# Will this change to a Trainium2 kernel pass its check?

The kernel runs 3 model parts in a row (lintf, moonenc, read2) on the 8 cores of one Trainium2 chip. It is written with Tile and Bass and kept as a source tree under src/, which a build step joins into one file. The check builds it, runs it in the instruction-level simulator with the race detector on, and compares the outputs with a reference. The source before the change passes.

## The change

~~~diff
--- a/src/common/arena.py
+++ b/src/common/arena.py
@@ -23,8 +23,8 @@
     "lintf.finish": (0, 1),
     "moon.norm": (7, 5), "moon.k_q": (0, 2), "moon.v": (4, 5), "moon.heads": (3, 6),
     "moon.scores": (0, 1),
-    "moon.rows": 4, "moon.by_token": 5, "moon.weights": (5, 6, 7),
-    "moon.values": (0, 2), "moon.mix": (1, 3),
+    "moon.rows": 4, "moon.by_token": 7, "moon.weights": (5, 6),
+    "moon.mix": (7, 0, 2),
     "moon.project": 0, "moon.up": (1, 2, 3), "moon.down": 4,
     "read.enter": 0, "read.gate": 0, "read.roots": (1, 5), "read.hid": 2, "read.down": (3, 4),
     "read.logits": (0, 1, 2, 3), "read.flip": (4, 5), "read.out": (6, 7), "read.merge": (0, 4),
--- a/src/moonenc/attend.py
+++ b/src/moonenc/attend.py
@@ -5,53 +5,40 @@
     done = {}
     with k.tc.tile_critical(name=f"moon_attend{l}", done=done):
         touch(k.nc.vector, t.qB, t.nm, t.mix, t.inv)
-        touch(k.nc.scalar, t.V, t.pT, t.qB, t.mixT)
+        touch(k.nc.scalar, t.V, t.pT, t.mixT)
         touch(k.nc.gpsimd, t.kB, t.vB)
         scores.order_queries(k, t)
         scores.order(k, t)
         warm.inline(k, 4, idle)
         tensor(k, t)
-        for i in range(6):
-            scores.maximum(k, t, i)
-        scores.keep(k, t, 1)
-        for c in range(2):
-            weigh.divide(k, t, c)
+        vector(k, t)
         scalar(k, t)
         finish(k, t, done)
         whole(done)
 def tensor(k, t):
-    for i in range(4):
-        scores.multiply(k, t, i)
-    weigh.flip_values(k, t)
-    scores.flip(k, t, 0)
-    scores.multiply(k, t, 4)
-    weigh.multiply(k, t, 0)
-    weigh.multiply(k, t, 1)
-    scores.multiply(k, t, 5)
-    for n in range(2, 5):
-        weigh.multiply(k, t, n)
-    scores.flip(k, t, 1)
-    for n in range(5, 9):
-        weigh.multiply(k, t, n)
-        if n >= 6:
-            warm.inline(k, 4, 1)
-    weigh.values(k, t, 0)
-    for n in range(9, 12):
-        weigh.multiply(k, t, n)
-        warm.inline(k, 4, 1)
-    weigh.flip(k, t, 0)
-    warm.inline(k, 4, 3)
-    weigh.values(k, t, 1)
-    warm.inline(k, 4, 3)
-    weigh.flip(k, t, 1)
+    order = ("s0 s1 t0 s2 v t1 s3 w0 t2 s4 w1 w2 t3 s5 w3 m0 t4 w4 w5 m1 t5 w6 w7 m2 m3 w8 f0 m4 f1 m5 f2").split()
+    steps = {"s": scores.multiply, "t": scores.flip, "w": weigh.multiply, "m": weigh.values, "f": weigh.flip}
+    for step in order:
+        if step == "v":
+            weigh.flip_values(k, t)
+        else:
+            steps[step[0]](k, t, int(step[1:]))
+def vector(k, t):
+    for i in range(7):
+        if i < 6:
+            scores.maximum(k, t, i)
+        if i:
+            scores.keep(k, t, i - 1)
+    for g in range(3):
+        weigh.divide(k, t, g)
 def scalar(k, t):
     weigh.keep_values(k, t)
-    scores.keep(k, t, 0)
-    for n in range(12):
+    for n in range(weigh.COUNT):
         weigh.exp(k, t, n)
-    weigh.keep(k, t, 0)
-    weigh.keep(k, t, 1)
+    for g in range(3):
+        weigh.keep(k, t, g)
 def finish(k, t, done):
-    counts(done, (k.e0, 1), (k.e1, 2), (k.score, 6), (k.score_d, 6), (k.flip, 5), (k.flip_d, 1), (k.mm, 12), (k.exp, 12), (k.pv, 2), (k.pv_d, 2))
+    counts(done, (k.e0, 1), (k.e1, 2), (k.score, 6), (k.score_d, 6), (k.low, 6), (k.flip, 4), (k.flip_d, 6), (k.mm, weigh.COUNT), (k.exp, weigh.COUNT),
+           (k.pv, 3), (k.pv_d, 3))
     done[(k.flip_a, 4)] = [t.mixT, t.got, t.qB, t.kB, t.vB, t.nm, t.mix, t.inv, t.V, t.pT, k.const.ident, *k.banks]
 
--- a/src/moonenc/enter.py
+++ b/src/moonenc/enter.py
@@ -55,7 +55,7 @@
         touch(k.nc.vector, t.h, t.hT, t.turn, t.hd_k, t.out)
         touch(k.nc.scalar, t.hT, t.hd_k, t.out)
         touch(k.nc.gpsimd, k.norm.root)
-        norm.run(k, t, rows[:, :WIDTH], "moonenc_g_a", l, 0, 0, 0, 8 if beside else 17, beside)
+        norm.run(k, t, rows[:, :WIDTH], "moonenc_g_a", l, 0, 0, 0, 8 if beside else 12, beside)
         norm.ready(k, 0, 0)
         project(k, t, l, 0)
         project(k, t, l, 1)
--- a/src/moonenc/plan.py
+++ b/src/moonenc/plan.py
@@ -12,7 +12,7 @@
             (f"b_dn{l}", "moon", at + 24128, (1, 416), BF),
         ]
     return k.arena.place_all("moon", rows + [
-        ("pT", "live", 0, (128, 2, 6, 384), BF),
+        ("pT", "live", 0, (128, 4608), BF),
         ("turn", "live", 0, (96, 4, 8, 16, 2), F32),
         ("out", "live", 4096, (52, 8, 3, 96), BF),
         ("vB", "live", 4608, (52, 768), BF),
--- a/src/moonenc/scores.py
+++ b/src/moonenc/scores.py
@@ -1,5 +1,5 @@
 from src.common.arena import PSUM
-from src.common import flips, softmax, warm
+from src.common import flips, softmax
 from src.moonenc.config import HALF, HEAD, MAX_ROW
 ROWS = PSUM["moon.rows"]
 def order_queries(k, t):
@@ -11,7 +11,6 @@
     k.nc.tensor.wait_ge(k.e0, 1)
     if i >= 2:
         k.nc.tensor.wait_ge(k.score_d, i - 1)
-    warm.inline(k, 2 * (i % 2), 1)
     for c in range(2):
         out = k.banks[2 * (i % 2) + c][:, 128 * (1 - c):128 * (1 - c) + HALF].rearrange("p (r t) -> p r t", r=4)
         put = k.nc.tensor.matmul(out, t.qB[:, 128 * i:128 * i + 128], t.got[:, 4 * c:4 * c + 4, 0, :], start=True, stop=True)
@@ -19,17 +18,12 @@
 def maximum(k, t, i):
     k.nc.vector.wait_ge(k.score, i + 1)
     softmax.lowest(k, t.nm[:, i:i + 1], k.pairs[PSUM["moon.scores"][i % 2]][:, 128:896]).then_inc(k.score_d, 1)
-def flip(k, t, c):
-    k.nc.tensor.wait_ge(k.score_d, 3 * c + 3)
-    if c:
-        k.nc.tensor.wait_ge(k.flip_a, 2)
-    for j in range(3):
-        i = 3 * c + j
-        put = k.nc.tensor.transpose(k.half(ROWS)[MAX_ROW:MAX_ROW + 1, 128 * j:128 * j + 128], t.nm[:, i:i + 1], k.const.ident[:])
-    put.then_inc(k.flip, 1)
-def keep(k, t, c):
-    engine, event = ((k.nc.scalar, k.flip_a), (k.nc.vector, k.flip_d))[c]
-    row = slice(MAX_ROW, MAX_ROW + 1)
-    engine.wait_ge(k.flip, 2 + c)
-    flips.copy_out(engine, t.qB[row, HALF * c:HALF * c + HALF], k.half(ROWS)[row, :HALF]).then_inc(event, 1)
+def flip(k, t, i):
+    k.nc.tensor.wait_ge(k.score_d, i + 1)
+    k.nc.tensor.wait_ge(k.flip_d, i)
+    k.nc.tensor.transpose(k.half(ROWS)[MAX_ROW:MAX_ROW + 1, 128 * i:128 * i + 128], t.nm[:, i:i + 1], k.const.ident[:]).then_inc(k.low, 1)
+def keep(k, t, i):
+    row, tile = slice(MAX_ROW, MAX_ROW + 1), slice(128 * i, 128 * i + 128)
+    k.nc.vector.wait_ge(k.low, i + 1)
+    flips.copy_out(k.nc.vector, t.qB[row, tile], k.half(ROWS)[row, tile]).then_inc(k.flip_d, 1)
 
--- a/src/moonenc/weigh.py
+++ b/src/moonenc/weigh.py
@@ -1,8 +1,10 @@
 from src.common.arena import PSUM
 from src.common import softmax
 from src.common.products import product
-from src.moonenc.config import HALF, HEAD, SCALE, TILES
-UNITS, BANKS, FLIP_BANKS, V_BANK = PSUM["moon.weights"], PSUM["moon.values"], PSUM["moon.mix"], PSUM["moon.by_token"]
+from src.moonenc.config import HEAD, SCALE, TILES
+UNITS, BANKS, V_BANK = PSUM["moon.weights"], PSUM["moon.mix"], PSUM["moon.by_token"]
+GROUPS = ((0, 1, 2), (3, 4), (5,))
+COUNT = TILES * TILES // 4
 def flip_values(k, t):
     k.nc.tensor.wait_ge(k.e1, 2)
     for j in range(TILES):
@@ -13,34 +15,39 @@
     src = k.half(V_BANK)[:, :HEAD * TILES].rearrange("p (j e) -> p j e", j=TILES)
     k.nc.scalar.copy(t.V[:, :, :HEAD], src).then_inc(k.flip_a, 1)
 def multiply(k, t, n):
-    c, j = n // 6, n % 6
-    k.nc.tensor.wait_ge(*((k.flip_a, 2), (k.flip_d, 1))[c])
+    blocks = [divmod(b, TILES) for b in range(4 * n, 4 * n + 4)]
     k.nc.tensor.wait_ge(k.e1, 1)
-    if n >= 3:
-        k.nc.tensor.wait_ge(k.exp, n - 2)
-    k.nc.tensor.matmul(k.banks[UNITS[n % 3]][:, :HALF], t.kB[:, 128 * j:128 * j + 128], t.qB[:, HALF * c:HALF * c + HALF],
-                       start=True, stop=True).then_inc(k.mm, 1)
+    k.nc.tensor.wait_ge(k.flip_d, blocks[-1][0] + 1)
+    if n >= 2:
+        k.nc.tensor.wait_ge(k.exp, n - 1)
+    for m, (i, j) in enumerate(blocks):
+        put = k.nc.tensor.matmul(k.banks[UNITS[n % 2]][:, 128 * m:128 * m + 128], t.kB[:, 128 * j:128 * j + 128], t.qB[:, 128 * i:128 * i + 128],
+                                 start=True, stop=True)
+    put.then_inc(k.mm, 1)
 def exp(k, t, n):
     k.nc.scalar.wait_ge(k.mm, n + 1)
-    softmax.weights(k, t.pT[:, n // 6, n % 6, :], k.banks[UNITS[n % 3]][:, :HALF], SCALE).then_inc(k.exp, 1)
-def values(k, t, c):
-    k.nc.tensor.wait_ge(k.exp, 6 * c + 6)
-    k.nc.tensor.wait_ge(k.score_d, 6)
-    for j in range(3):
-        steps = [(t.pT[:, c, n, 128 * j:128 * j + 128], t.V[:, n, :]) for n in range(TILES)]
-        put = product(k, k.banks[BANKS[c]][:, 53 * j:53 * j + 53], steps)
-    put.then_inc(k.pv, 1)
-def divide(k, t, c):
-    ps = k.banks[BANKS[c]][:, :159].rearrange("p (j e) -> p j e", j=3)
-    k.nc.vector.wait_ge(k.pv, c + 1)
-    softmax.divided(k, t.mix[:, 3 * c:3 * c + 3, :], ps[:, :, :HEAD], ps[:, :, HEAD], t.inv[:, 3 * c:3 * c + 3], [128, 3, HEAD]).then_inc(k.pv_d, 1)
-def flip(k, t, c):
-    k.nc.tensor.wait_ge(k.pv_d, c + 1)
-    for j in range(3):
-        put = k.nc.tensor.transpose(k.half(FLIP_BANKS[c])[:HEAD, 128 * j:128 * j + 128], t.mix[:, 3 * c + j, :], k.const.ident[:])
+    softmax.weights(k, t.pT[:, 512 * n:512 * n + 512], k.banks[UNITS[n % 2]][:], SCALE).then_inc(k.exp, 1)
+def values(k, t, i):
+    g = next(g for g, tiles in enumerate(GROUPS) if i in tiles)
+    k.nc.tensor.wait_ge(k.exp, (TILES * i + TILES - 1) // 4 + 1)
+    k.nc.tensor.wait_ge(*((k.flip_a, 1), (k.score_d, 5), (k.score_d, 6))[g])
+    at = 53 * (i - GROUPS[g][0])
+    steps = [(t.pT[:, 128 * (TILES * i + j):128 * (TILES * i + j) + 128], t.V[:, j, :]) for j in range(TILES)]
+    put = product(k, k.banks[BANKS[g]][:, at:at + 53], steps)
+    if i == GROUPS[g][-1]:
+        put.then_inc(k.pv, 1)
+def divide(k, t, g):
+    first, count = GROUPS[g][0], len(GROUPS[g])
+    ps = k.banks[BANKS[g]][:, :53 * count].rearrange("p (j e) -> p j e", j=count)
+    k.nc.vector.wait_ge(k.pv, g + 1)
+    softmax.divided(k, t.mix[:, first:first + count, :], ps[:, :, :HEAD], ps[:, :, HEAD], t.inv[:, first:first + count], [128, count, HEAD]).then_inc(k.pv_d, 1)
+def flip(k, t, g):
+    k.nc.tensor.wait_ge(k.pv_d, g + 1)
+    for n, i in enumerate(GROUPS[g]):
+        put = k.nc.tensor.transpose(k.half(BANKS[g])[:HEAD, 128 * n:128 * n + 128], t.mix[:, i, :], k.const.ident[:])
     put.then_inc(k.flip, 1)
-def keep(k, t, c):
-    k.nc.scalar.wait_ge(k.flip, 4 + c)
-    dst = t.mixT[:].rearrange("p s t -> p (s t)")[:, HALF * c:HALF * c + HALF]
-    k.nc.scalar.copy(dst, k.half(FLIP_BANKS[c])[:HEAD, :HALF]).then_inc(k.flip_a, 1)
+def keep(k, t, g):
+    first, width = 128 * GROUPS[g][0], 128 * len(GROUPS[g])
+    k.nc.scalar.wait_ge(k.flip, 2 + g)
+    k.nc.scalar.copy(t.mixT[:].rearrange("p s t -> p (s t)")[:, first:first + width], k.half(BANKS[g])[:HEAD, :width]).then_inc(k.flip_a, 1)
 
~~~

## Review

The diff rewrites the moonenc attention into per-tile score flips and three output groups. This read is to find out how src/moonenc/attend.py stands before the change: which counts the critical section uses.

~~~text
$ cat -n src/moonenc/attend.py | sed -n '1,60p'
1	from src.common import warm
2	from src.common.core import counts, touch, whole
3	from src.moonenc import scores, weigh
4	def run(k, t, l, idle):
5	    done = {}
6	    with k.tc.tile_critical(name=f"moon_attend{l}", done=done):
7	        touch(k.nc.vector, t.qB, t.nm, t.mix, t.inv)
8	        touch(k.nc.scalar, t.V, t.pT, t.qB, t.mixT)
9	        touch(k.nc.gpsimd, t.kB, t.vB)
10	        scores.order_queries(k, t)
11	        scores.order(k, t)
12	        warm.inline(k, 4, idle)
13	        tensor(k, t)
14	        for i in range(6):
15	            scores.maximum(k, t, i)
16	        scores.keep(k, t, 1)
17	        for c in range(2):
18	            weigh.divide(k, t, c)
19	        scalar(k, t)
20	        finish(k, t, done)
21	        whole(done)
22	def tensor(k, t):
23	    for i in range(4):
24	        scores.multiply(k, t, i)
25	    weigh.flip_values(k, t)
26	    scores.flip(k, t, 0)
27	    scores.multiply(k, t, 4)
28	    weigh.multiply(k, t, 0)
29	    weigh.multiply(k, t, 1)
30	    scores.multiply(k, t, 5)
31	    for n in range(2, 5):
32	        weigh.multiply(k, t, n)
33	    scores.flip(k, t, 1)
34	    for n in range(5, 9):
35	        weigh.multiply(k, t, n)
36	        if n >= 6:
37	            warm.inline(k, 4, 1)
38	    weigh.values(k, t, 0)
39	    for n in range(9, 12):
40	        weigh.multiply(k, t, n)
41	        warm.inline(k, 4, 1)
42	    weigh.flip(k, t, 0)
43	    warm.inline(k, 4, 3)
44	    weigh.values(k, t, 1)
45	    warm.inline(k, 4, 3)
46	    weigh.flip(k, t, 1)
47	def scalar(k, t):
48	    weigh.keep_values(k, t)
49	    scores.keep(k, t, 0)
50	    for n in range(12):
51	        weigh.exp(k, t, n)
52	    weigh.keep(k, t, 0)
53	    weigh.keep(k, t, 1)
54	def finish(k, t, done):
55	    counts(done, (k.e0, 1), (k.e1, 2), (k.score, 6), (k.score_d, 6), (k.flip, 5), (k.flip_d, 1), (k.mm, 12), (k.exp, 12), (k.pv, 2), (k.pv_d, 2))
56	    done[(k.flip_a, 4)] = [t.mixT, t.got, t.qB, t.kB, t.vB, t.nm, t.mix, t.inv, t.V, t.pT, k.const.ident, *k.banks]
~~~

The old attend.py counts k.flip to 5, k.flip_d to 1 and k.flip_a to 4 and has no k.low. Whether k.low is an existing semaphore, how src/common/core.py counts and touches, and what banks, pairs and half are, is what this read is to find out.

~~~text
$ cat -n src/common/core.py | sed -n '1,80p'
1	from concourse import mybir
2	from src.common import arena
3	BF, F32 = mybir.dt.bfloat16, mybir.dt.float32
4	Act, Alu, AX = mybir.ActivationFunctionType, mybir.AluOpType, mybir.AxisListType
5	EVENTS = (
6	    "stat", "rsq", "shift", "scaled",
7	    "flip", "flip_a", "flip_d",
8	    "mm", "mm_a", "mm_d",
9	    "low", "exp", "top",
10	    "val", "val_a",
11	    "score", "score_a", "score_d",
12	    "pv", "pv_d", "pv_a",
13	    "e0", "e1", "e2", "e3",
14	)
15	class Core:
16	    def __init__(self, tc):
17	        self.tc, self.nc = tc, tc.nc
18	        nc = self.nc
19	        self.arena = arena.Arena(nc)
20	        self.pairs = [nc.alloc_psum_tensor(f"pair{b}", [128, 1024], F32) for b in range(arena.PAIRED // 2)]
21	        single = [nc.alloc_psum_tensor(f"bank{b}", [128, 512], F32) for b in range(arena.PAIRED, arena.BANKS)]
22	        self.banks = [pair[:, 512 * h:512 * h + 512] for pair in self.pairs for h in range(2)] + [one[:] for one in single]
23	        for name in EVENTS:
24	            setattr(self, name, tc.alloc_semaphore(name))
25	        self.pace = tc.alloc_semaphore("pace")
26	    def half(self, b):
27	        return self.banks[b].bitcast(BF)
28	    def close(self):
29	        self.arena.close()
30	def counts(done, *pairs):
31	    for event, count in pairs:
32	        done.setdefault((event, count), [])
33	def whole(done):
34	    for event, tensors in done.items():
35	        handles = {str(one.name): one for one in (getattr(t, "tensor", t) for t in tensors)}
36	        done[event] = [one[:] for one in handles.values()]
37	def touch(engine, *tensors):
38	    engine.clobber_nop([engine.lower_ap(getattr(t, "tensor", t)[:]) for t in tensors])
~~~

The core.py lines gave the list of named semaphores, with low, exp, pv and flip_d among them, the place of the first banks as halves of the pairs, and the fact that touch emits a clobber on one engine. This read is to find out the whole of src/moonenc/scores.py before the change: MAX_ROW's use, order_queries, order and the score waits.

~~~text
$ cat -n src/moonenc/scores.py | sed -n '1,40p'
1	from src.common.arena import PSUM
2	from src.common import flips, softmax, warm
3	from src.moonenc.config import HALF, HEAD, MAX_ROW
4	ROWS = PSUM["moon.rows"]
5	def order_queries(k, t):
6	    k.nc.vector.tensor_copy(t.qB[:HEAD].rearrange("p (r t) -> p r t", r=8), t.got[:HEAD, :, 1, :]).then_inc(k.e0, 1)
7	def order(k, t):
8	    for dst, n in ((t.kB, 0), (t.vB, 2)):
9	        k.nc.gpsimd.tensor_copy(dst[:HEAD].rearrange("p (r t) -> p r t", r=8), t.got[:HEAD, :, n, :]).then_inc(k.e1, 1)
10	def multiply(k, t, i):
11	    k.nc.tensor.wait_ge(k.e0, 1)
12	    if i >= 2:
13	        k.nc.tensor.wait_ge(k.score_d, i - 1)
14	    warm.inline(k, 2 * (i % 2), 1)
15	    for c in range(2):
16	        out = k.banks[2 * (i % 2) + c][:, 128 * (1 - c):128 * (1 - c) + HALF].rearrange("p (r t) -> p r t", r=4)
17	        put = k.nc.tensor.matmul(out, t.qB[:, 128 * i:128 * i + 128], t.got[:, 4 * c:4 * c + 4, 0, :], start=True, stop=True)
18	    put.then_inc(k.score, 1)
19	def maximum(k, t, i):
20	    k.nc.vector.wait_ge(k.score, i + 1)
21	    softmax.lowest(k, t.nm[:, i:i + 1], k.pairs[PSUM["moon.scores"][i % 2]][:, 128:896]).then_inc(k.score_d, 1)
22	def flip(k, t, c):
23	    k.nc.tensor.wait_ge(k.score_d, 3 * c + 3)
24	    if c:
25	        k.nc.tensor.wait_ge(k.flip_a, 2)
26	    for j in range(3):
27	        i = 3 * c + j
28	        put = k.nc.tensor.transpose(k.half(ROWS)[MAX_ROW:MAX_ROW + 1, 128 * j:128 * j + 128], t.nm[:, i:i + 1], k.const.ident[:])
29	    put.then_inc(k.flip, 1)
30	def keep(k, t, c):
31	    engine, event = ((k.nc.scalar, k.flip_a), (k.nc.vector, k.flip_d))[c]
32	    row = slice(MAX_ROW, MAX_ROW + 1)
33	    engine.wait_ge(k.flip, 2 + c)
34	    flips.copy_out(engine, t.qB[row, HALF * c:HALF * c + HALF], k.half(ROWS)[row, :HALF]).then_inc(event, 1)
~~~

The bank assignment of moon.by_token, moon.weights and moon.mix is changed by the diff. This read is to find out the whole PSUM table in src/common/arena.py.

~~~text
$ cat -n src/common/arena.py | sed -n '1,80p'
1	from concourse import mybir
2	BF, F32 = mybir.dt.bfloat16, mybir.dt.float32
3	SIZE = {BF: 2, F32: 4}
4	REGIONS = {
5	    "const": (0, 6400),
6	    "mail": (6400, 3392),
7	    "moon": (9792, 66560),
8	    "table": (76352, 55296),
9	    "flip": (131648, 55296),
10	    "live": (186944, 25888),
11	}
12	TOTAL = 212832
13	BANKS, PAIRED = 8, 4
14	PSUM = {
15	    "lintf.flip": (0, 1),
16	    "lintf.sums": (5, 6, 7, 5),
17	    "lintf.qkv": (2, 3), "lintf.heads": 5,
18	    "lintf.rows": 4,
19	    "lintf.scores": 6, "lintf.state": 7,
20	    "lintf.mix": (0, 1, 0),
21	    "lintf.project": (0, 1), "lintf.norm2": (2, 3),
22	    "lintf.up": (0, 1, 2, 3, 4, 5, 6, 7), "lintf.down": (0, 1, 2, 3),
23	    "lintf.finish": (0, 1),
24	    "moon.norm": (7, 5), "moon.k_q": (0, 2), "moon.v": (4, 5), "moon.heads": (3, 6),
25	    "moon.scores": (0, 1),
26	    "moon.rows": 4, "moon.by_token": 5, "moon.weights": (5, 6, 7),
27	    "moon.values": (0, 2), "moon.mix": (1, 3),
28	    "moon.project": 0, "moon.up": (1, 2, 3), "moon.down": 4,
29	    "read.enter": 0, "read.gate": 0, "read.roots": (1, 5), "read.hid": 2, "read.down": (3, 4),
30	    "read.logits": (0, 1, 2, 3), "read.flip": (4, 5), "read.out": (6, 7), "read.merge": (0, 4),
31	    "table": (0, 1, 2, 3),
32	    "idle": 6,
33	}
34	class Arena:
35	    def __init__(self, nc):
36	        self.nc, self.base, self.placed = nc, -(-nc.sbuf_base // 32) * 32, {}
37	        self.slab = nc.sbuf_tensor("slab", [128, TOTAL // 4], F32)
38	        self.slab.__enter__()
39	    def close(self):
40	        self.slab.__exit__(None, None, None)
41	    def place(self, name, region, at, shape, dtype):
42	        first, size = REGIONS[region]
43	        need = SIZE[dtype]
44	        for n in shape[1:]:
45	            need *= n
46	        assert at % 32 == 0 and at + need <= size, f"{name}: {at} + {need} bytes in {region} ({size})"
47	        assert name not in self.placed, name
48	        self.placed[name] = self.nc.alloc_sbuf_tensor_at(name, list(shape), dtype, offset=self.base + first + at)
49	        return self.placed[name]
50	    def place_all(self, prefix, rows):
51	        out = type(prefix, (), {})()
52	        for name, region, at, shape, dtype in rows:
53	            setattr(out, name, self.place(f"{prefix}_{name}", region, at, shape, dtype))
54	        return out
~~~

The diff shows pT as a flat 4608 column tile at live offset 0. This read is to find out which tiles of src/moonenc/plan.py lie in the same bytes as pT.

~~~text
$ cat -n src/moonenc/plan.py | sed -n '1,60p'
1	import concourse.bass as bass
2	from src.common.core import BF, F32
3	from src.moonenc.config import KP
4	def place(k):
5	    rows = [(f"w_{n}{l}", "moon", 3328 * j, (KP, 4, 416), BF) for j, n in enumerate("qkv") for l in range(2)]
6	    rows += [(f"w_o{l}", "moon", 9984, (52, 8, 416), BF) for l in range(2)]
7	    for l in range(2):
8	        at = 16640 + 24960 * l
9	        rows += [
10	            (f"w_up{l}", "moon", at, (KP + 1, 4, 1664), BF),
11	            (f"w_dn{l}", "moon", at + 13312, (128, 13, 416), BF),
12	            (f"b_dn{l}", "moon", at + 24128, (1, 416), BF),
13	        ]
14	    return k.arena.place_all("moon", rows + [
15	        ("pT", "live", 0, (128, 2, 6, 384), BF),
16	        ("turn", "live", 0, (96, 4, 8, 16, 2), F32),
17	        ("out", "live", 4096, (52, 8, 3, 96), BF),
18	        ("vB", "live", 4608, (52, 768), BF),
19	        ("gT", "live", 0, (128, 13, 96), BF),
20	        ("got", "live", 17952, (128, 8, 3, 96), BF),
21	        ("kB", "flip", 51200, (128, 768), BF),
22	        ("qB", "flip", 52736, (128, 768), BF),
23	        ("V", "flip", 54304, (128, 6, 53), BF),
24	        ("mix", "live", 9216, (128, 6, 52), BF),
25	        ("mixT", "live", 9856, (52, 8, 96), BF),
26	        ("hd_k", "live", 9216, (96, 8, 52), BF),
27	        ("hd_q", "live", 10048, (96, 8, 52), BF),
28	        ("mixA", "live", 11392, (52, 8, 96), BF),
29	        ("h", "live", 12928, (96, 416), BF),
30	        ("hT", "live", 24896, (128, 4, 96), BF),
31	        ("x", "live", 22848, (96, 416), F32),
32	        ("nm", "live", 24512, (128, 6), BF),
33	        ("inv", "live", 24544, (128, 6), F32),
34	        ("tab", "live", 24576, (96, 2, 16, 2), F32),
35	        ("raw", "live", 24832, (96, 2, 16), BF),
36	        ("y1", "live", 12928, (96, 416), BF),
37	    ])
38	def weight(t, name, l):
39	    return getattr(t, f"{name}{l}")
40	def loads(t, ins, l):
41	    return qkvo_loads(t, ins, l) + mlp_loads(t, ins, l)
42	def qkvo_loads(t, ins, l):
43	    out = []
44	    for n in "kqv":
45	        w = weight(t, f"w_{n}", l)
46	        out.append((w, w[:], ins[f"moonenc_w_{n}"][l].rearrange("(p k) n -> p k n", p=KP)))
47	    w = weight(t, "w_o", l)
48	    return out + [(w, w[:], ins["moonenc_w_o"][l].rearrange("(h e) n -> e h n", h=8))]
49	def mlp_loads(t, ins, l):
50	    up, dn, bd = (weight(t, n, l) for n in ("w_up", "w_dn", "b_dn"))
51	    return [
52	        (up, up[:KP], ins["moonenc_w_up"][l].rearrange("(p k) n -> p k n", p=KP)),
53	        (up, up[KP:, 3, :], ins["moonenc_b_up"][l].rearrange("(o n) -> o n", o=1)),
54	        (dn, dn[:], ins["moonenc_w_down"][l].rearrange("(k p) n -> p k n", p=128)),
55	        (bd, bd[:], ins["moonenc_b_down"][l].rearrange("(o n) -> o n", o=1)),
56	    ]
57	def angle_loads(t, ins, pid):
58	    return [(t.raw, t.raw[16 * i:16 * i + 16, j, :], ins[n][bass.ds(pid * 16 + 128 * i, 16), :])
59	            for j, n in enumerate(("moonenc_cos", "moonenc_sin")) for i in range(6)]
~~~

The diff passes 12 where 17 stood in the norm.run call of src/moonenc/enter.py. This read is to find out the banks of enter.py and how its section ends.

~~~text
$ cat -n src/moonenc/enter.py | sed -n '1,80p'
1	from src.common.arena import PSUM
2	from src.common import flips, norms
3	from src.common.core import Alu, counts, touch, whole
4	from src.common.products import product
5	from src.moonenc import norm
6	from src.moonenc.config import HEAD, HEADS, KP, KT, OWN, TURN, WIDTH
7	from src.moonenc.plan import weight
8	BANKS, V_BANKS, FLIP_BANKS = PSUM["moon.k_q"], PSUM["moon.v"], PSUM["moon.heads"]
9	def project(k, t, l, n):
10	    w = weight(t, ("w_k", "w_q")[n], l)
11	    steps = [(t.hT[:KP, kk, :], w[:, kk, :]) for kk in range(KT)]
12	    product(k, k.banks[BANKS[n]][:OWN, :WIDTH], steps).then_inc(k.mm, 1)
13	def values(k, t, l, g):
14	    w = weight(t, "w_v", l)
15	    for j in range(4):
16	        at = HEAD * (4 * g + j)
17	        steps = [(w[:, kk, at:at + HEAD], t.hT[:KP, kk, :]) for kk in range(KT)]
18	        put = product(k, k.banks[V_BANKS[g]][:HEAD, OWN * j:OWN * j + OWN], steps)
19	    put.then_inc(k.val, 1)
20	def keep_values(k, t, g):
21	    k.nc.scalar.wait_ge(k.val, g + 1)
22	    src = k.banks[V_BANKS[g]][:HEAD, :4 * OWN].rearrange("p (h t) -> p h t", h=4)
23	    k.nc.scalar.copy(t.out[:, 4 * g:4 * g + 4, 2, :], src).then_inc(k.val_a, 1)
24	def turn(k, t, n):
25	    nc, z = k.nc, k.banks[BANKS[n]][:OWN, :WIDTH].rearrange("p (h e) -> p h e", h=HEADS)[:, :, :TURN]
26	    hd, shape = (t.hd_k, t.hd_q)[n], [OWN, HEADS, TURN]
27	    by = [t.turn[:, 2 * n + j].rearrange("p h d e -> p h (d e)") for j in range(2)]
28	    nc.vector.wait_ge(k.mm, 1 + n)
29	    for j in range(2):
30	        table = t.tab[:, j:j + 1].rearrange("p o d e -> p o (d e)").to_broadcast(shape)
31	        put = nc.vector.tensor_tensor(by[j], z, table, op=Alu.mult)
32	    put.then_inc(k.low, 1)
33	    nc.vector.drain()
34	    cos, sin = t.turn[:, 2 * n], t.turn[:, 2 * n + 1]
35	    out = hd[:, :, :TURN].rearrange("p h (d e) -> p h d e", e=2)
36	    nc.vector.tensor_tensor(out[:, :, :, 0], cos[:, :, :, 0], sin[:, :, :, 1], op=Alu.subtract)
37	    nc.vector.tensor_tensor(out[:, :, :, 1], cos[:, :, :, 1], sin[:, :, :, 0], op=Alu.add).then_inc(k.top, 1)
38	def rest(k, t, n):
39	    z = k.banks[BANKS[n]][:OWN, :WIDTH].rearrange("p (h e) -> p h e", h=HEADS)
40	    k.nc.scalar.wait_ge(k.low, n + 1)
41	    k.nc.scalar.copy((t.hd_k, t.hd_q)[n][:, :, TURN:], z[:, :, TURN:]).then_inc(k.exp, 1)
42	def flip(k, t, n):
43	    hd = (t.hd_k, t.hd_q)[n]
44	    k.nc.tensor.wait_ge(k.top, n + 1)
45	    k.nc.tensor.wait_ge(k.exp, n + 1)
46	    flips.flip(k, FLIP_BANKS[n], [hd[:, h, :] for h in range(HEADS)], OWN).then_inc(k.flip, 1)
47	def keep(k, t, n):
48	    engine, event = ((k.nc.scalar, k.flip_a), (k.nc.vector, k.flip_d))[n]
49	    engine.wait_ge(k.flip, 3 + n)
50	    src = k.half(FLIP_BANKS[n])[:HEAD, :HEADS * OWN].rearrange("p (h t) -> p h t", h=HEADS)
51	    flips.copy_out(engine, t.out[:, :, n, :], src).then_inc(event, 1)
52	def run(k, t, l, rows, beside=None):
53	    done, c, b = {}, k.const, k.banks
54	    with k.tc.tile_critical(name=f"moon_enter{l}", done=done):
55	        touch(k.nc.vector, t.h, t.hT, t.turn, t.hd_k, t.out)
56	        touch(k.nc.scalar, t.hT, t.hd_k, t.out)
57	        touch(k.nc.gpsimd, k.norm.root)
58	        norm.run(k, t, rows[:, :WIDTH], "moonenc_g_a", l, 0, 0, 0, 8 if beside else 17, beside)
59	        norm.ready(k, 0, 0)
60	        project(k, t, l, 0)
61	        project(k, t, l, 1)
62	        values(k, t, l, 0)
63	        turn(k, t, 0)
64	        rest(k, t, 0)
65	        flip(k, t, 0)
66	        values(k, t, l, 1)
67	        turn(k, t, 1)
68	        keep_values(k, t, 0)
69	        keep(k, t, 0)
70	        rest(k, t, 1)
71	        flip(k, t, 1)
72	        keep_values(k, t, 1)
73	        keep(k, t, 1)
74	        more = norms.finish(k, done, 1)
75	        counts(done, (k.flip, 4), (k.flip_a, 2), (k.mm, 2), (k.low, 2), (k.top, 2), (k.exp, 2), (k.val, 2))
76	        done[(k.val_a, 2)] = [t.out, b[3], b[5], b[7]]
77	        done[(k.flip_d, 2)] = [
78	            t.out, rows, t.h, t.hd_k, t.hd_q, t.hT, t.tab, t.turn, weight(t, "w_k", l), weight(t, "w_q", l), weight(t, "w_v", l), c.ident, c.late_f, *b, *more,
79	        ]
80	        if beside:
~~~

The enter.py lines showed k.flip, k.low, k.top and others in counts at the end of the section. This read is to find out how norm.run uses the argument that the change lowers from 17 to 12.

~~~text
$ cat -n src/moonenc/norm.py | sed -n '1,60p'
1	from src.common.arena import PSUM
2	from src.common import constants, flips, norms, warm
3	from src.moonenc.config import EPS, KP, KT, OWN
4	BANKS = PSUM["moon.norm"]
5	def run(k, t, x, gain, l, flipped, left_a, left_d, idle, beside=None):
6	    nc = k.nc
7	    gains = constants.column(k, gain, 4 * l)
8	    norms.stats(k, 0, x, OWN, EPS)
9	    norms.shift(k, 0, OWN)
10	    norms.scale(k, 0, t.h[:], x, OWN, nc.vector)
11	    warm.inline(k, PSUM["idle"], idle)
12	    nc.tensor.wait_ge(k.scaled, 1)
13	    for g in range(2):
14	        nc.tensor.wait_ge((k.flip_a, k.flip_d)[g], (left_a, left_d)[g])
15	        blocks = [t.h[:, n::KT] for n in (2 * g, 2 * g + 1)]
16	        flips.flip(k, BANKS[g], blocks, OWN).then_inc(k.flip, 1)
17	        engine = (nc.scalar, nc.vector)[g]
18	        engine.wait_ge(k.flip, flipped + g + 1)
19	        for j in range(2):
20	            n = 2 * g + j
21	            put = flips.gain_out(engine, t.hT[:KP, n, :], k.half(BANKS[g])[:KP, j * OWN:(j + 1) * OWN], gains[:KP, n:n + 1])
22	        put.then_inc((k.flip_a, k.flip_d)[g], 1)
23	    warm.inline(k, PSUM["idle"], 2)
24	    if beside:
25	        beside.copy()
26	def ready(k, left_a, left_d):
27	    k.nc.tensor.wait_ge(k.flip_a, left_a + 1)
28	    k.nc.tensor.wait_ge(k.flip_d, left_d + 1)
~~~

The scores.py and arena.py lines showed score banks as pairs 0 and 1, so banks 0 to 3, and the row bank 4. This read is to find out how softmax.py forms lowest, weights and divided.

~~~text
$ cat -n src/common/softmax.py | sed -n '1,60p'
1	from src.common.core import Act, Alu, AX
2	def lowest(k, dst, src):
3	    return k.nc.vector.tensor_reduce(dst, src, axis=AX.X, op=Alu.max, negate=True)
4	def highest(k, dst, src):
5	    return k.nc.vector.tensor_reduce(dst, src, axis=AX.X, op=Alu.max)
6	def weights(k, dst, src, scale=1.0, minus=None, total=None):
7	    more = {} if minus is None else {"bias": minus}
8	    return k.nc.scalar.activation(dst, src, Act.Exp, scale=scale, accum_out=total, **more)
9	def divided(k, dst, src, sums, inverse, shape):
10	    nc = k.nc
11	    nc.vector.reciprocal(inverse, sums)
12	    nc.vector.drain()
13	    return nc.vector.tensor_tensor(dst, src, inverse.unsqueeze(len(shape) - 1).to_broadcast(shape), op=Alu.mult)
~~~

The arena.py lines showed moon.rows on bank 4 and idle on bank 6, where moon.weights also lies. This read is to find out what warm.inline issues, on which bank and with which operands.

~~~text
$ cat -n src/common/warm.py | sed -n '1,60p'
1	def inline(k, bank, count, blocks=4):
2	    ident = k.const.ident
3	    wide = ident[:].rearrange("p (o n) -> p o n", o=1).to_broadcast([128, blocks, 128])
4	    for _ in range(count):
5	        k.nc.tensor.matmul(k.banks[bank][:, :128 * blocks].rearrange("p (o n) -> p o n", o=blocks), ident[:], wide, start=True, stop=True)
~~~

The lines of warm.py showed that warm.inline issues its matmuls without a wait of its own and writes the bank it is given: norm.py gives bank 6, attend.py bank 4, and scores.py before the change bank 0 or 2. The plan.py lines put vB at live bytes 4608 to 6144, inside pT at 0 to 9216. This read is to find out in weigh.py whether flip_values signals k.flip after the last vB read, ahead of the first exponential.

~~~text
$ cat -n src/moonenc/weigh.py | sed -n '1,50p'
1	from src.common.arena import PSUM
2	from src.common import softmax
3	from src.common.products import product
4	from src.moonenc.config import HALF, HEAD, SCALE, TILES
5	UNITS, BANKS, FLIP_BANKS, V_BANK = PSUM["moon.weights"], PSUM["moon.values"], PSUM["moon.mix"], PSUM["moon.by_token"]
6	def flip_values(k, t):
7	    k.nc.tensor.wait_ge(k.e1, 2)
8	    for j in range(TILES):
9	        put = k.nc.tensor.transpose(k.half(V_BANK)[:, HEAD * j:HEAD * j + HEAD], t.vB[:, 128 * j:128 * j + 128], k.const.ident[:HEAD, :HEAD])
10	    put.then_inc(k.flip, 1)
11	def keep_values(k, t):
12	    k.nc.scalar.wait_ge(k.flip, 1)
13	    src = k.half(V_BANK)[:, :HEAD * TILES].rearrange("p (j e) -> p j e", j=TILES)
14	    k.nc.scalar.copy(t.V[:, :, :HEAD], src).then_inc(k.flip_a, 1)
15	def multiply(k, t, n):
16	    c, j = n // 6, n % 6
17	    k.nc.tensor.wait_ge(*((k.flip_a, 2), (k.flip_d, 1))[c])
18	    k.nc.tensor.wait_ge(k.e1, 1)
19	    if n >= 3:
20	        k.nc.tensor.wait_ge(k.exp, n - 2)
21	    k.nc.tensor.matmul(k.banks[UNITS[n % 3]][:, :HALF], t.kB[:, 128 * j:128 * j + 128], t.qB[:, HALF * c:HALF * c + HALF],
22	                       start=True, stop=True).then_inc(k.mm, 1)
23	def exp(k, t, n):
24	    k.nc.scalar.wait_ge(k.mm, n + 1)
25	    softmax.weights(k, t.pT[:, n // 6, n % 6, :], k.banks[UNITS[n % 3]][:, :HALF], SCALE).then_inc(k.exp, 1)
26	def values(k, t, c):
27	    k.nc.tensor.wait_ge(k.exp, 6 * c + 6)
28	    k.nc.tensor.wait_ge(k.score_d, 6)
29	    for j in range(3):
30	        steps = [(t.pT[:, c, n, 128 * j:128 * j + 128], t.V[:, n, :]) for n in range(TILES)]
31	        put = product(k, k.banks[BANKS[c]][:, 53 * j:53 * j + 53], steps)
32	    put.then_inc(k.pv, 1)
33	def divide(k, t, c):
34	    ps = k.banks[BANKS[c]][:, :159].rearrange("p (j e) -> p j e", j=3)
35	    k.nc.vector.wait_ge(k.pv, c + 1)
36	    softmax.divided(k, t.mix[:, 3 * c:3 * c + 3, :], ps[:, :, :HEAD], ps[:, :, HEAD], t.inv[:, 3 * c:3 * c + 3], [128, 3, HEAD]).then_inc(k.pv_d, 1)
37	def flip(k, t, c):
38	    k.nc.tensor.wait_ge(k.pv_d, c + 1)
39	    for j in range(3):
40	        put = k.nc.tensor.transpose(k.half(FLIP_BANKS[c])[:HEAD, 128 * j:128 * j + 128], t.mix[:, 3 * c + j, :], k.const.ident[:])
41	    put.then_inc(k.flip, 1)
42	def keep(k, t, c):
43	    k.nc.scalar.wait_ge(k.flip, 4 + c)
44	    dst = t.mixT[:].rearrange("p s t -> p (s t)")[:, HALF * c:HALF * c + HALF]
45	    k.nc.scalar.copy(dst, k.half(FLIP_BANKS[c])[:HEAD, :HALF]).then_inc(k.flip_a, 1)
~~~

The weigh.py lines showed that flip_values signals k.flip after its last read of vB, one k.flip and one k.flip_a increment from the value step, and that the old values step waited for k.exp and k.score_d. This read is to find out what the configuration fixes for HEAD, SCALE and TILES, of which HEAD and TILES enter the new slices.

~~~text
$ cat -n src/moonenc/config.py | sed -n '1,20p'
1	EPS = 1e-5
2	LAYERS = 2
3	OWN, WIDTH = 96, 416
4	KT, KP = 4, 104
5	HEADS, HEAD = 8, 52
6	TURN = 32
7	SCALE = 0.138675049
8	TOKENS, TILES, HALF = 768, 6, 384
9	MAX_ROW = 64
10	GROUPS = ((0, 5), (5, 10), (10, 13))
~~~

The config.py lines gave HEAD 52, TILES 6, MAX_ROW 64. Each block is tile i, key j at pT column 128 times (6i+j), with 9 groups of 4. The open question is whether the changed kernel passes the check.

## Verdict

1. The change flips each score maximum separately, packs four weight blocks per matmul group, and splits the output into three groups.
2. Row bank 4: flip i waits flip_d i, so vector's copy of tile i-1 precedes the next write. Weights wait for flip_d of their last tile; block 4n+3 gives tiles 0,1,1,2,3,3,4,5,5.
3. Banks 5 and 6: group n waits exp n-1, so group n-2 was read.
4. Bank 7: values wait flip_a 1 after V is copied; output flips wait pv_d 1. Bank 0 waits score_d 5 (maximum 4), bank 2 score_d 6 (maximum 5); their flips wait pv_d 2 and 3.
5. pT stays 4608*2 = 9216 bytes, ending where mix starts. vB (4608 to 6144) lies inside it, but scalar waits k.flip 1 after PE's last vB read. Values for tile i wait exp (6i+5)//4+1.
6. Deadlock weighs most. Vector takes maximum i, then keep i-1; PE's s(i+1) precedes t(i), so every wait has its producer ahead. keep_values needs v, before w0.
7. Counts match: flip 1+3, flip_a 1+3, low 6, flip_d 6, mm and exp 9, pv 3.
8. Scalar no longer writes qB, so its touch is not needed; 12 for 17 drops warm matmuls without waits.

Forecast: passes.

## The check

~~~text
tile_stack_lintf_moonenc_read2.py: 46 modules, 1946 lines
Relative error of output 0 in the simulator: 2.978e-03
Relative error of output 1 in the simulator: 3.471e-03
Relative error of output 2 in the simulator: 1.013e-02
1 passed
~~~

## What the pass rests on

The check answered the question: the changed kernel passes, with relative errors 2.978e-03, 3.471e-03 and 1.013e-02. Steps m0 and m3 also stand behind k.exp or k.score_d waits, so their own waits likely matter less. This patch is to find out whether the wait on k.flip_d in scores.flip alone orders tensor's writes with vector's reads of bank 4.

The wait for k.flip_d at i in scores.flip holds tensor's transpose of maximum i until vector has copied maximum i-1 out of bank 4. The two touch different columns, but the same bank and the same quadrant, at partition 64. Without it, t1 waits for score_d 2, which maximum 1 gives, while keep 0 stands behind maximum 1 on vector; s2 and v before t1 wait for nothing later. Nothing then orders t1's write with keep 0's read, so the race detector should report a PsumBankConflict.

~~~diff
--- a/src/moonenc/scores.py
+++ b/src/moonenc/scores.py
@@ -20,7 +20,6 @@
     softmax.lowest(k, t.nm[:, i:i + 1], k.pairs[PSUM["moon.scores"][i % 2]][:, 128:896]).then_inc(k.score_d, 1)
 def flip(k, t, i):
     k.nc.tensor.wait_ge(k.score_d, i + 1)
-    k.nc.tensor.wait_ge(k.flip_d, i)
     k.nc.tensor.transpose(k.half(ROWS)[MAX_ROW:MAX_ROW + 1, 128 * i:128 * i + 128], t.nm[:, i:i + 1], k.const.ident[:]).then_inc(k.low, 1)
 def keep(k, t, i):
     row, tile = slice(MAX_ROW, MAX_ROW + 1), slice(128 * i, 128 * i + 128)
~~~

The build should succeed and the simulator should stop with a PsumBankConflict on bank 4 between tensor's transpose in scores.flip and vector's copy of the maximum row in scores.keep, likely in the first moonenc attention; no deadlock is likely.

~~~text
tile_stack_lintf_moonenc_read2.py: 46 modules, 1945 lines
E   concourse.bass_interp.WorkerRaceCondition: Worker process crashed during simulation: 1 (exit code 1), 2 (exit code 1), 3 (exit code 1), 4 (exit code 1), 5 (exit code 1), 7 (exit code 1), 8 (exit code 1)
E   Worker 1 raised bass_rust.PsumBankConflict: PSUM bank conflict (core 0): DVE READ(bank4) and the earlier PE WRITE(bank4) both use PSUM bank 4, partitions 64-95, and nothing orders them: the earlier instruction is PE instruction #623 and engine DVE is only synchronized with PE instructions through #614. Two engines may not access one 2048-byte PSUM bank within the same 32-partition quadrant at the same time, reads included and whether or not their bytes overlap (here partitions 64-64 on PE and 64-64 on DVE): the bank is one single-ported RAM per partition and the hardware does not arbitrate. On trn2 the NEFF runs to completion and NRT reports TRAINIUM_NC_ERROR_TYPE_PSUM_COLLISION (NRT_EXEC_COMPLETED_WITH_ERR, code 1004), a colliding read can return corrupted data and a colliding Activation or DVE write is mostly dropped; measured for every pairing of a PE write, an Activation read or write and a DVE read or write in one block, clean across quadrants and across banks. Order the two with a semaphore wait, or put them on different banks. (neuron-cc's scheduler fences such pairs, in a
E   Prior Instruction I-1755 :  PE Matmult wait:S[score_d]>=8 out=[dt.bfloat16@bank4_set+65664:[[1024, 1], [1, 128]]] in=[dt.bfloat16@timed_kernel/const_ident_94_set:[[128, 128], [1, 128]], dt.bfloat16@timed_kernel/moon_nm_196_set+1:[[6, 128], [1, 1]]] start_tensor_calc=True stop_tensor_calc=True is_transpose=True tile_size=(128, 32) tile_position=(0, 64)  update:S[low]++1 layer=timed_kernel
E   Current Instruction I-1899 : DVE TensorCopy wait:S[low]>=3 out=[dt.bfloat16@timed_kernel/moon_qB_186_set+49152:[[768, 1], [1, 128]]] in=[dt.bfloat16@bank4_set+65536:[[1024, 1], [1, 128]]]  update:S[flip_d]++1 layer=timed_kernel
E   Prior WRITE AP: PhysicalAccessPattern(ap=[[1024, 1], [1, 128]], offset=65664, dtype=dt.bfloat16, dynamic_ap_info=None, memref='bank4', memsetref='bank4_set', shape_register=None, bass_ap=None)
E   Current READ AP: PhysicalAccessPattern(ap=[[1024, 1], [1, 128]], offset=65536, dtype=dt.bfloat16, dynamic_ap_info=None, memref='bank4', memsetref='bank4_set', shape_register=None, bass_ap=None)
E   Prior Instruction Traceback:
E     File "test_sim_stack_lintf_moonenc_read2.py", line 1161, in test_tile_stack_lintf_moonenc_read2
E       _rtest()
E     File "test_sim_stack_lintf_moonenc_read2.py", line 867, in test_tile_stack_lintf_moonenc_read2
E       _ret = tile_stack_lintf_moonenc_read2_kernel(tc, ins, outs)
E     File "src/main.py:13, in tile_stack_lintf_moonenc_read2_kernel
E       schedule__run(tc, ins, outs)
E     File "src/schedule.py:15, in schedule__run
E       schedule__program(k, lt, mt, rt, ins, outs)
E     File "src/schedule.py:43, in schedule__program
E       moonenc_layer__attend_and_share(k, mt, 0, 4)
E     File "src/moonenc/layer.py:15, in moonenc_layer__attend_and_share
E       moonenc_attend__run(k, t, l, idle)
E     File "src/moonenc/attend.py:13, in moonenc_attend__run
E       moonenc_attend__tensor(k, t)
E     File "src/moonenc/attend.py:25, in moonenc_attend__tensor
E       steps[step[0]](k, t, int(step[1:]))
E     File "src/moonenc/scores.py:23, in moonenc_scores__flip
E       k.nc.tensor.transpose(k.half(moonenc_scores__ROWS)[moonenc_config__MAX_ROW:moonenc_config__MAX_ROW + 1, 128 * i:128 * i + 128], t.nm[:, i:i + 1], k.const.ident[:]).then_inc(k.low, 1)
E   Current Instruction Traceback:
E     File "test_sim_stack_lintf_moonenc_read2.py", line 1161, in test_tile_stack_lintf_moonenc_read2
E       _rtest()
E     File "test_sim_stack_lintf_moonenc_read2.py", line 867, in test_tile_stack_lintf_moonenc_read2
E       _ret = tile_stack_lintf_moonenc_read2_kernel(tc, ins, outs)
E     File "src/main.py:13, in tile_stack_lintf_moonenc_read2_kernel
E       schedule__run(tc, ins, outs)
E     File "src/schedule.py:15, in schedule__run
E       schedule__program(k, lt, mt, rt, ins, outs)
E     File "src/schedule.py:43, in schedule__program
E       moonenc_layer__attend_and_share(k, mt, 0, 4)
E     File "src/moonenc/layer.py:15, in moonenc_layer__attend_and_share
E       moonenc_attend__run(k, t, l, idle)
E     File "src/moonenc/attend.py:14, in moonenc_attend__run
E       moonenc_attend__vector(k, t)
...
E       common_flips__copy_out(k.nc.vector, t.qB[row, tile], k.half(moonenc_scores__ROWS)[row, tile]).then_inc(k.flip_d, 1)
E     File "src/common/flips.py:9, in common_flips__copy_out
E       return (engine.copy if hasattr(engine, "activation") else engine.tensor_copy)(dst, src)
E   (The other workers' errors are in this exception's `raised`, and on stderr.)
1 failed
~~~

## Why

In src/moonenc/scores.py, the changed flip writes maximum i into its own 128 columns of bank 4. For i of 1 or more, the tensor engine first waits for k.flip_d to reach i, the count raised by the vector engine's copy of maximum i-1 in keep. With that wait the check passed. With it removed, the run ended in PsumBankConflict: the transpose for tile 1 (offset 65664) and the copy of tile 0 (offset 65536) both use bank 4 at partition 64, and nothing orders them. The runs isolate this wait alone; the other waits, counts and bank choices were not tested separately.

Here the score maxima passed through bank 4 cleanly where, within an attention, each call of scores.flip after the first waited for the previous call's copy, and collided where that wait was removed.

Read before the verdict: src/moonenc/attend.py:1-60, src/common/core.py:1-80, src/moonenc/scores.py:1-40, src/common/arena.py:1-80, src/moonenc/plan.py:1-60, src/moonenc/enter.py:1-80, src/moonenc/norm.py:1-60, src/common/softmax.py:1-60, src/common/warm.py:1-60, src/moonenc/weigh.py:1-50, src/moonenc/config.py:1-20.
